# Will this change to a Trainium2 kernel pass its check?

The kernel runs 3 model parts in a row (persimmon, moonl, qwen317) on the 8 cores of one Trainium2 chip. It is written with Tile and Bass and kept as a source tree under src/, which a build step joins into one file. The check builds it, runs it in the instruction-level simulator with the race detector on, and compares the outputs with a reference. The source before the change passes.

## The change

~~~diff
--- a/src/common/exchange.py
+++ b/src/common/exchange.py
@@ -36,27 +36,35 @@
         for lo, hi, tile in chunks:
             last = ex.gather(tile[:], own[:, lo * n : hi * n])
     return chunks, last
-def to_rank0(ctx, stream, slot, mine, whole, behind=None, then=lambda: None):
+def to_rank0(ctx, stream, pieces, whole, behind=None, then=lambda: None):
     tc = ctx.tc
     with tc.collective(replica_groups=GROUP, shared_outs=[whole], sems=1, stream=stream) as cc:
         (got,) = cc.sems
         for arm in tc.SwitchCoreId([mybir.EngineType.Pool], n=128):
-            rank = arm.logical % CORES
+            rank, sent = arm.logical % CORES, []
             if rank:
                 peer = get_cc_xor_peer_info(arm.logical, rank)
-                send = cc.remote_dma(slot(rank), mine, remote_sem=got, pid=peer.peer_pid, routing_id=peer.peer_routing_id,
-                                     dma_engine_mask=peer.peer_dma_mask)
+                for slot, mine in pieces:
+                    sent.append(cc.remote_dma(slot(rank), mine, remote_sem=got, pid=peer.peer_pid, routing_id=peer.peer_routing_id,
+                                              dma_engine_mask=peer.peer_dma_mask))
             else:
                 total = sum(bin(get_cc_xor_peer_info(arm.logical + r, r).peer_dma_mask).count("1") for r in range(1, CORES))
                 cc.wait_entry_barrier(synchronizes=[whole])
-                send = ctx.nc.gpsimd.dma_start(out=slot(0), in_=mine)
-                cc.wait_inc(got, total, acquire=[whole])
+                for slot, mine in pieces:
+                    sent.append(ctx.nc.gpsimd.dma_start(out=slot(0), in_=mine))
+                cc.wait_inc(got, total * len(pieces), acquire=[whole])
                 then()
-            if behind is not None:
+            for send in sent if behind is not None else ():
                 order.after(ctx, send, behind, "others have the DMA engines")
-def publish(ctx, n, mine, tiles, behind):
-    whole = ctx.nc.dram_tensor(f"whole_{n}", [tiles, CORES, OWN, mine.shape[-1]], BF)
+def publish(ctx, name, n, y, blocks, behind=None):
+    count = sum(hi - lo for lo, hi in blocks)
+    whole, at, pieces, stores = ctx.nc.dram_tensor(f"whole_{name}", [count, CORES, OWN, y.shape[-1]], BF), 0, [], []
+    for lo, hi in blocks:
+        part = whole[at : at + hi - lo]
+        one = hi - lo == 1
+        pieces.append((lambda rank, part=part, one=one: part[0, rank] if one else part[:, rank], y[OWN * lo : OWN * hi, :]))
+        stores.append((ctx.outs[n][128 * lo : 128 * hi, :], part.rearrange("i r j f -> (i r j) f")))
+        at += hi - lo
     flat = whole[:, :, :, :].rearrange("i r j f -> (i r j) f")
-    to_rank0(ctx, f"publish_{n}", lambda rank: whole[:, rank, :, :], mine, flat, behind,
-             lambda: ctx.nc.gpsimd.dma_start(out=ctx.outs[n][:, :], in_=flat))
+    to_rank0(ctx, f"publish_{name}", pieces, flat, behind, lambda: [ctx.nc.gpsimd.dma_start(out=out, in_=in_) for out, in_ in stores])
 
--- a/src/common/places.py
+++ b/src/common/places.py
@@ -40,16 +40,16 @@
     "m_mixT": (2, A + 30), "m_one": (1 / 32, *(A + 55 + i / 32 for i in range(16))), "m_sq": (1, A + 38),
     "m_x3": (6, A + 32), "m_n3": (3, A + 39), "m_h3": (2, A + 42), "m_h3_all": (7.5, W + 88.5, W + 91, W + 96),
     "m_hid": (5, A + 44), "m_th": (1.25, A + 10, A + 11.25), "m_gate": (1.25, A + 12.5, A + 13.75),
-    "m_part": (3, A + 55, A + 58), "m_arrived": (3, A, A + 3, A + 6, A + 16, A + 19), "m_y1": (3, W + 116),
+    "m_part": (3, A + 55, A + 58, W + 103.5, W + 88.5), "m_arrived": (3, A, A + 3, A + 6, A + 16, A + 19), "m_y1": (3, W + 116),
 }
 QWEN = {
     "k_past": (4, A + 10, W + 106.5, W + 84, W + 110.5), "v_past": (16, W),
     "q_kT": (8, W + 16, A + 24), "q_w_qkv": (16, W + 60), "q_w_o": (8, W + 76),
     "q_sums": (1 / 32, A + 61), "q_sq": (1, A + 22.5), "q_n": (4, W + 119), "q_hT_own": (0.5, W + 123), "q_hT": (4, W + 24),
     "q_h": (4, W + 31), "q_part": (1, W + 35), "q_arrived": (8, W + 36), "q_y2": (1, W + 44), "q_one": (0.125, W + 45),
-    "q_qk": (1, W + 45.125), "q_u": (1, W + 46.125), "q_t": (1, W + 47.125), "q_sq2": (1, W + 48.125), "q_qkv": (0.75, W + 49.125),
-    "q_qm": (1, W + 50), "q_p": (1, W + 51), "q_pT": (1, W + 52), "q_dot": (0.5, W + 53), "q_fresh": (0.0625, W + 53.5),
-    "q_mix": (0.125, W + 53.625),
+    "q_qk": (1, W + 45.125), "q_u": (1, W + 46.125), "q_t": (1, W + 28), "q_sq2": (1, W + 29), "q_qkv": (0.75, W + 30),
+    "q_qm": (1, A + 10), "q_p": (1, A + 11), "q_pT": (1, A + 12), "q_dot": (0.5, A + 13), "q_fresh": (0.0625, A + 13.5),
+    "q_mix": (0.125, A + 13.625),
 }
 PLACES = CONST | PERSIMMON | MOONL | QWEN
 
--- a/src/moonl/down.py
+++ b/src/moonl/down.py
@@ -1,12 +1,17 @@
 from src.common.arena import Banks
 from src.common.exchange import Exchange
 from src.common.pipeline import Pipeline
-from src.common.types import ALU, BF, ENGINES, F32, OWN, P
+from src.common.types import ALU, BF, F32, OWN, P
 from src.moonl import config as c
-ORDER = (4, 0, 1, 2, 3)
-def tile(ctx, plan, i, pipe, ring):
-    nc, part, banks = ctx.nc, ctx.tile("m_part", [P, c.WIDTH], BF), [ring.next([P, 512], F32) for _ in range(c.WIDTH // 512)]
-    with pipe.section() as s:
+FIRST = c.TILES - 1
+def begin(ctx, plan):
+    plan.arrived = {i: ctx.tile("m_arrived", [P, c.WIDTH], BF) for i in range(c.TILES)}
+    plan.y, plan.parts = ctx.tile("m_y1", [c.MY_TOKENS, c.WIDTH], BF), {}
+    plan.pipe, plan.ring, plan.sums = Pipeline(ctx, "m_down"), Banks(ctx, "m_down", (0, 1, 2)), Banks(ctx, "m_sum", [6])
+def tile(ctx, plan, i):
+    nc, part = ctx.nc, ctx.tile("m_part", [P, c.WIDTH], BF)
+    banks = [plan.ring.next([P, 512], F32) for _ in range(c.WIDTH // 512)]
+    with plan.pipe.section() as s:
         for a, y in enumerate(banks):
             cols = slice(512 * a, 512 * a + 512)
             for k in range(c.HT):
@@ -17,35 +22,18 @@
             s.add(engine, nc.scalar.mul(part[:, cols], y[:], 0.5) if engine == "act" else nc.vector.tensor_scalar_mul(part[:, cols], y[:], 0.5))
         s.finish([plan.hid, plan.w_down], "full")
         s.finish([part, *banks], "act", "dve")
-    return part
-def collect(ctx, plan, tiles, ring, chunks=range(c.WIDTH // 512), done=None):
-    n = c.MY_TOKENS
-    lo, hi = OWN * min(tiles), OWN * (max(tiles) + 1)
-    for a in (512 * k for k in chunks):
-        y = ring.next([n, 512], F32)
+    plan.parts[i] = part
+def send(ctx, plan, stream, tiles):
+    with Exchange(ctx, [plan.arrived[i][:] for i in tiles], stream) as ex:
+        for i in tiles:
+            ex.scatter(plan.arrived[i][:], plan.parts[i][:], "R (S j) f -> S (R j) f", j=OWN)
+def collect(ctx, plan, tiles, done=lambda a: None):
+    n, lo, hi = c.MY_TOKENS, 32 * (OWN * min(tiles) // 32), OWN * (max(tiles) + 1)
+    for a in range(0, c.WIDTH, 512):
+        y = plan.sums.next([n, 512], F32)
         for t, i in enumerate(tiles):
             ctx.nc.tensor.matmul(y[:], ctx.const.pick_i[:, i, :n], plan.arrived[i][:, a : a + 512], start=t == 0,
                                  stop=t == len(tiles) - 1)
         ctx.nc.vector.tensor_tensor(plan.y[lo:hi, a : a + 512], y[lo:hi, :], plan.x3[lo:hi, a : a + 512], ALU.add)
-        if done:
-            done(a // 512)
-def run(ctx, plan, squares, normed, send):
-    plan.arrived = {i: ctx.tile("m_arrived", [P, c.WIDTH], BF) for i in ORDER}
-    plan.y = ctx.tile("m_y1", [c.MY_TOKENS, c.WIDTH], BF)
-    pipe, ring, sums = Pipeline(ctx, "m_down"), Banks(ctx, "m_down", range(6)), Banks(ctx, "m_sum", [6])
-    def scatter(ex, i, part):
-        ex.scatter(plan.arrived[i][:], part[:], "R (S j) f -> S (R j) f", j=OWN)
-    first, *rest = ORDER
-    with ctx.tc.manual_schedule(engines=ENGINES):
-        with Exchange(ctx, [plan.arrived[first][:]], "m_first") as ex:
-            scatter(ex, first, tile(ctx, plan, first, pipe, ring))
-        parts = [tile(ctx, plan, rest[0], pipe, ring)]
-        collect(ctx, plan, [first], sums, done=squares)
-        normed()
-        parts.append(tile(ctx, plan, rest[1], pipe, ring))
-        send()
-        with Exchange(ctx, [plan.arrived[i][:] for i in rest], "m_down") as ex:
-            for n, i in enumerate(rest):
-                scatter(ex, i, parts[n] if n < 2 else tile(ctx, plan, i, pipe, ring))
-    return [lambda k=k: collect(ctx, plan, rest, sums, (k,)) for k in range(c.WIDTH // 512)]
+        done(a // 512)
 
--- a/src/qwen317/attention.py
+++ b/src/qwen317/attention.py
@@ -8,7 +8,7 @@
     nc.tensor.transpose(ps[:], plan.qkv[:, 0, :], ctx.const.ident[:])
     qm = ctx.tile("q_qm", [P, c.BATCH, c.PAIR], BF)
     nc.vector.tensor_tensor(qm[:], ps[:, : c.PAIR].unsqueeze(1).broadcast_to([P, c.BATCH, c.PAIR]), plan.of_batch[:], ALU.mult)
-    s = Banks(ctx, "q_s", [1]).next([c.ROWS, c.PAST], F32)
+    s = Banks(ctx, "q_s", [4]).next([c.ROWS, c.PAST], F32)
     for b in range(c.BATCH):
         g = b % c.GROUPS
         nc.tensor.matmul(s[32 * g : 32 * g + 32, :], qm[:, b, :], plan.kT[b // 8][:, b % 8, :], start=b < c.GROUPS,
--- a/src/qwen317/out.py
+++ b/src/qwen317/out.py
@@ -17,7 +17,7 @@
                              start=False, stop=d == 1)
     part = ctx.tile("q_part", [P, 512], BF)
     nc.scalar.copy(part[:], ps[:])
-    exchange.to_rank0(ctx, "out", lambda r: plan.parts[:, r, :], part[:], plan.parts[:])
+    exchange.to_rank0(ctx, "out", [(lambda r: plan.parts[:, r, :], part[:])], plan.parts[:])
 def store(ctx, plan):
     nc = ctx.nc
     y = Banks(ctx, "q_y2", [0]).next([P, 512], F32)
--- a/src/schedule.py
+++ b/src/schedule.py
@@ -2,7 +2,6 @@
 from src.common.arena import Banks
 from src.common.types import ENGINES
 from src.moonl import attention as m_attention
-from src.moonl import config as m
 from src.moonl import down as m_down
 from src.moonl import latent
 from src.moonl import loads as m_loads
@@ -79,35 +78,42 @@
     ctx.stream.hold(plan.hg_arrived)
     q_loads.values(ctx, after)
     m_up.run(ctx, plan)
-    exchange.publish(ctx, 0, plan.y0[:], p.TILES, plan.hg_arrived)
+    exchange.publish(ctx, "0", 0, plan.y0, [(0, p.TILES)], plan.hg_arrived)
     ctx.stage()
+    return lambda: [q_loads.turn_keys(ctx, after, quarter, keys[quarter], Banks(ctx, "kT", [5, 7])) for quarter in (2, 3)]
+def moonl_ends_and_qwen(ctx, before, plan, turn_keys):
     ctx.const.log_and_exp(ctx)
-    def normed():
-        take.normed(ctx, after, plan.y)
-        for quarter in (2, 3):
-            q_loads.turn_keys(ctx, after, quarter, keys[quarter], Banks(ctx, "kT", [7]))
-    sums = m_down.run(ctx, plan, lambda a: take.squares(ctx, after, plan.y, a), normed, lambda: take.send(ctx, after))
-    ctx.stage()
-    return sums
-def qwen(ctx, before, plan, sums):
+    m_down.begin(ctx, before)
     with ctx.tc.manual_schedule(engines=ENGINES):
+        m_down.tile(ctx, before, m_down.FIRST)
+        m_down.send(ctx, before, "m_first", (m_down.FIRST,))
+        m_down.tile(ctx, before, 0)
+        m_down.collect(ctx, before, (m_down.FIRST,), lambda a: take.squares(ctx, plan, before.y, a))
+        take.normed(ctx, plan, before.y)
+        m_down.tile(ctx, before, 1)
+        take.send(ctx, plan)
+        m_down.send(ctx, before, "m_down", (0, 1))
+        turn_keys()
         out.begin(ctx, plan, before.y)
         take.copies(ctx, plan)
         ps = q_heads.project(ctx, plan)
-        sums[0]()
+        m_down.tile(ctx, before, 2)
         q_heads.norm_and_turn(ctx, plan, ps)
-        sums[1]()
         s = q_attention.scores(ctx, plan)
-        sums[2]()
+        m_down.tile(ctx, before, 3)
+        m_down.send(ctx, before, "m_down_2", (2, 3))
+        m_down.collect(ctx, before, (0, 1))
         q_attention.softmax(ctx, plan, s)
         q_attention.mix(ctx, plan)
         out.send(ctx, plan)
-        warm.pe(ctx, 14, plan.w_o[:, 0, :512])
+        warm.pe(ctx, 6, plan.w_o[:, 0, :512])
+        m_down.collect(ctx, before, (2, 3))
         out.store(ctx, plan)
-    exchange.publish(ctx, 1, before.y[:], m.TILES, plan.arrived)
+    exchange.publish(ctx, "1_a", 1, before.y, [(0, 2), (4, 5)])
+    exchange.publish(ctx, "1_b", 1, before.y, [(2, 4)])
 def run(ctx):
     first, second = Persimmon(), Moonl()
     finish, third = persimmon(ctx, first, second)
-    sums = moonl(ctx, second, third, finish)
-    qwen(ctx, second, third, sums)
+    turn_keys = moonl(ctx, second, third, finish)
+    moonl_ends_and_qwen(ctx, second, third, turn_keys)
 
~~~

## Review

The change moves tiles in places.py, splits the m_down exchange in two and reworks publish. The question here is which byte ranges places.py gives every tile and how A and W are defined.

~~~text
$ cat -n src/common/places.py | sed -n '1,70p'
1	SBUF_KB = 207.5
2	W, A = 16.5, 145.0
3	def _const(byte, size):
4	    return (size / 1024, byte / 1024)
5	CONST = {
6	    "ident": _const(0, 256), "mask": _const(256, 256), "ones": _const(512, 256), "pick": _const(768, 32),
7	    "vec": _const(800, 480), "eps": (32 / 1024, 1280 / 1024, 1312 / 1024), "own16": _const(1344, 32), "own": _const(1376, 192),
8	    "source": _const(9248, 64), "vec_rows": _const(1632, 256), "vec_raw": _const(1888, 256), "pick_i": _const(2848, 1152),
9	    "stats": (160 / 1024, *((2144 + 160 * i) / 1024 for i in range(4))),
10	    "rows": _const(4000, 4096),
11	    "x_own": _const(8096, 4096),
12	    "q_raw": _const(8096, 1024), "own_row": _const(9120, 64), "head": _const(9184, 32), "head_block": _const(9216, 32),
13	    "table": _const(12192, 3072), "swing": _const(15264, 1536),
14	    "m_turn_k": _const(12192, 512), "m_turn_q": _const(12704, 512), "m_cs": _const(13216, 256),
15	    "q_table": _const(13472, 2048), "of_batch": _const(15520, 1024),
16	}
17	PERSIMMON = {
18	    "w_qkv_in": (24, W + 24), "w_qkv": (24, W),
19	    "w_o": (16, *(W + 24 + 16 * a for a in range(4))),
20	    "w_up": (16, *(W + 88.5 + 16 * m for m in range(2))),
21	    "w_down": (8, W, W + 8, W + 16, W + 120.5),
22	    "h": (24, A), "b_qkv": (1.5, A + 59.5), "bias": (1.5, W + 124.5), "moments": (1 / 32, A + 56.5), "first_moments": (1 / 32, A + 56.625, A + 56.6875), "all_moments": (1 / 4, A + 56.75), "x_mine": (4, A + 47), "b_col": (1, A + 57),
23	    "x": (4, *(W + 88.5 + 4 * i for i in range(6))), "n1": (4, *(W + 112.5 + 4 * i for i in range(3))),
24	    "qT": (6, A + 24), "kT": (3, A + 30), "v": (3, A + 33), "sq": (2, A + 36), "qn": (2, A + 38, A + 40), "turned": (1, A + 42, A + 43),
25	    "tmp": (2, A + 44), "p": (1.5, A + 47, A + 48.5, A + 50), "pT": (1.5, A + 51.5, A + 53, A + 54.5),
26	    "one": (1 / 32, *(A + 56 + i / 32 for i in range(16))), "mix_out": (3, A + 56.5), "mix_in": (3, A + 59.5),
27	    "cs": (0.5, A + 46), "gains": (0.5, A + 46.5),
28	    "x1": (8, A + 24), "n2": (4, A + 32), "h2": (3, A + 36), "h2_all": (9, A, A + 3, A + 9, A + 15),
29	    "hid": (12, A + 39), "relu": (1.5, A + 51, A + 52.5, A + 54), "y0": (4, A + 51),
30	    "part": (6, A + 56, A + 32), "arrived": (6, *(A + 6 * a for a in range(4))),
31	}
32	MOONL = {
33	    "m_w_q": (54, W + 24), "m_w_kv": (10.5, W + 78),
34	    "m_w_lift": (18, W + 88.5), "m_w_kT": (9, W + 106.5),
35	    "m_w_o": (12, W, W + 12, A + 39),
36	    "m_w_gu": (24, W + 24), "m_w_down": (12, W + 48),
37	    "m_n1": (3, W + 115.5), "m_h": (2, W + 118.5), "m_lat_own": (1, W + 120.5), "m_lat": (5, A), "m_latT": (5, A + 5),
38	    "m_qT": (2, A + 10), "m_rot": (1.5, A + 12), "m_t1": (3, A + 13.5), "m_t2": (3, W + 121.5), "m_rotT": (1, W + 124.5),
39	    "m_qL": (5.75, A + 32), "m_p": (1.25, A + 56, A + 57.25, A + 58.5), "m_pT": (2, A + 18, A + 20), "m_mixL": (5.75, A + 24),
40	    "m_mixT": (2, A + 30), "m_one": (1 / 32, *(A + 55 + i / 32 for i in range(16))), "m_sq": (1, A + 38),
41	    "m_x3": (6, A + 32), "m_n3": (3, A + 39), "m_h3": (2, A + 42), "m_h3_all": (7.5, W + 88.5, W + 91, W + 96),
42	    "m_hid": (5, A + 44), "m_th": (1.25, A + 10, A + 11.25), "m_gate": (1.25, A + 12.5, A + 13.75),
43	    "m_part": (3, A + 55, A + 58), "m_arrived": (3, A, A + 3, A + 6, A + 16, A + 19), "m_y1": (3, W + 116),
44	}
45	QWEN = {
46	    "k_past": (4, A + 10, W + 106.5, W + 84, W + 110.5), "v_past": (16, W),
47	    "q_kT": (8, W + 16, A + 24), "q_w_qkv": (16, W + 60), "q_w_o": (8, W + 76),
48	    "q_sums": (1 / 32, A + 61), "q_sq": (1, A + 22.5), "q_n": (4, W + 119), "q_hT_own": (0.5, W + 123), "q_hT": (4, W + 24),
49	    "q_h": (4, W + 31), "q_part": (1, W + 35), "q_arrived": (8, W + 36), "q_y2": (1, W + 44), "q_one": (0.125, W + 45),
50	    "q_qk": (1, W + 45.125), "q_u": (1, W + 46.125), "q_t": (1, W + 47.125), "q_sq2": (1, W + 48.125), "q_qkv": (0.75, W + 49.125),
51	    "q_qm": (1, W + 50), "q_p": (1, W + 51), "q_pT": (1, W + 52), "q_dot": (0.5, W + 53), "q_fresh": (0.0625, W + 53.5),
52	    "q_mix": (0.125, W + 53.625),
53	}
54	PLACES = CONST | PERSIMMON | MOONL | QWEN
~~~

In the old source, places.py line 2 sets W to 16.5 and A to 145, and m_w_down lies at W+48 for 12, beside q_w_qkv at W+60. The question here is how the tile allocator of src/ uses these places.

~~~text
$ cat -n src/common/arena.py | sed -n '1,80p'
1	from contextlib import ExitStack
2	from src.common.places import PLACES, SBUF_KB
3	KB = 1024
4	BANK = 2 * KB
5	SIZE = {"bfloat16": 2, "float32": 4}
6	class Arena:
7	    def __init__(self, tc):
8	        self.stack, self.count, self.turns = ExitStack(), 0, {}
9	        self.sb = self.stack.enter_context(tc.sbuf_pool(name="arena", bufs=1))
10	        self.ps = self.stack.enter_context(tc.psum_pool(name="banks", bufs=1))
11	    def _tag(self, name):
12	        self.count += 1
13	        return f"{name}_{self.count}"
14	    def tile(self, name, shape, dtype):
15	        size, *slots = PLACES[name]
16	        turn = self.turns[name] = self.turns.get(name, -1) + 1
17	        offset, need = int(slots[turn % len(slots)] * KB), SIZE[dtype.name]
18	        for n in shape[1:]:
19	            need *= n
20	        assert need <= size * KB and offset + need <= SBUF_KB * KB and offset % 32 == 0, (name, need, size, offset)
21	        return self.sb.tile(shape, dtype, name=name, tag=self._tag(name), offset=offset)
22	    def bank(self, name, shape, dtype, bank):
23	        return self.ps.tile(shape, dtype, name=name, tag=self._tag(name), offset=bank * BANK)
24	    def close(self):
25	        self.stack.close()
26	class Banks:
27	    def __init__(self, ctx, name, banks):
28	        self.mem, self.name, self.banks, self.turn = ctx.mem, name, list(banks), 0
29	    def next(self, shape, dtype):
30	        bank = self.banks[self.turn % len(self.banks)]
31	        self.turn += 1
32	        return self.mem.bank(self.name, shape, dtype, bank)
~~~

arena.py places SBUF tiles (line 21) and PSUM tiles (line 23) at fixed offsets. Hazards to decide: PSUM banks shared by m_down, q_s, kT and qwen tiles; SBUF overlaps. The question is which banks src/ assigns.

~~~text
$ grep -rnE 'Banks\(|\.bank\(' src
src/qwen317/attention.py:7:    ps = Banks(ctx, "q_qT", [5]).next([P, c.ROWS], BF)
src/qwen317/attention.py:11:    s = Banks(ctx, "q_s", [1]).next([c.ROWS, c.PAST], F32)
src/qwen317/attention.py:33:    ps, pT = Banks(ctx, "q_pT", [7]).next([P, c.ST, c.ROWS], BF), ctx.tile("q_pT", [P, c.ST, c.ROWS], BF)
src/qwen317/attention.py:37:    out = Banks(ctx, "q_mix", [5]).next([P, 2, c.BATCH], F32)
src/qwen317/take.py:21:    spread, ps = plan.n[OWN, :].rearrange("t (p k) -> t k p", k=c.KT), Banks(ctx, "q_hT", [7]).next([P, c.KT, c.BATCH], BF)
src/qwen317/heads.py:6:    ps = Banks(ctx, "q_qkv", [4]).next([c.ROWS, 4, c.HEAD], F32)
src/qwen317/out.py:7:    plan.part_ps, plan.parts = Banks(ctx, "q_o", [3]).next([P, 512], F32), ctx.tile("q_arrived", [P, CORES, 512], BF)
src/qwen317/out.py:23:    y = Banks(ctx, "q_y2", [0]).next([P, 512], F32)
src/moonl/latent.py:22:    turn.with_gain(ctx, Banks(ctx, "m_turn", [6, 7]), plan.n1, lambda k: plan.h[:, k, :], "moonl_g_a")
src/moonl/latent.py:25:    ps = Banks(ctx, "m_kv", [0]).next([n, c.LAT + c.ROT], F32)
src/moonl/latent.py:39:    plan.latT, ring = ctx.tile("m_latT", [P, c.LT + 1, c.TOKENS], BF), Banks(ctx, "m_latT", [6, 7])
src/moonl/down.py:35:    pipe, ring, sums = Pipeline(ctx, "m_down"), Banks(ctx, "m_down", range(6)), Banks(ctx, "m_sum", [6])
src/moonl/query.py:7:    plan.qT, ring = ctx.tile("m_qT", [P, c.HEADS, n], BF), Banks(ctx, "m_q", [4, 5])
src/moonl/query.py:16:    rot, ring = ctx.tile("m_rot", [n, c.HEADS, c.ROT], BF), Banks(ctx, "m_rot", [1, 2])
src/moonl/query.py:26:    ps = Banks(ctx, "m_rotT", [3]).next([P, c.PAIRS, n], BF)
src/moonl/query.py:32:    plan.qL, ring = ctx.tile("m_qL", [P, c.LT, c.TILES, 2, c.PAIRS, 16], BF), Banks(ctx, "m_qL", [0, 1, 2, 4, 5])
src/moonl/up.py:9:    ring = Banks(ctx, "m_gu", range(2, 2 + RING))
src/moonl/attention.py:33:    one_bank, two_banks = Banks(ctx, "m_s", [0, 1, 2, 3]), Banks(ctx, "m_s2", [0, 2])
src/moonl/attention.py:34:    ps_t, ps_m, waiting, pTs = Banks(ctx, "m_pT", [4, 5]), Banks(ctx, "m_mix", [6, 7]), [], {}
src/moonl/attention.py:65:    plan.mixT, ring = ctx.tile("m_mixT", [P, c.HEADS, n], BF), Banks(ctx, "m_lift", [0, 2])
src/moonl/loads.py:41:    plan.w_kT, ring = ctx.tile("m_w_kT", [P, c.HEADS, c.LAT], BF), Banks(ctx, "m_kT", [7, 6])
src/moonl/oproj.py:10:    ring = Banks(ctx, "m_x3", [4, 5, 6])
src/moonl/oproj.py:36:    turn.with_gain(ctx, Banks(ctx, "m_turn3", [0, 1]), rows, lambda k: own[:, k * n : k * n + n], "moonl_g_m", step=2)
src/schedule.py:74:    ring = Banks(ctx, "kT", [2, 3])
src/schedule.py:88:            q_loads.turn_keys(ctx, after, quarter, keys[quarter], Banks(ctx, "kT", [7]))
src/common/warm.py:5:    ps = Banks(ctx, "warm", [BANK]).next([P, 512], F32)
src/common/arena.py:32:        return self.mem.bank(self.name, shape, dtype, bank)
src/common/consts.py:60:        turned = ctx.mem.bank("vecT", [P, count], BF, 7)
src/persimmon/down.py:30:    pipe, ring, sums = Pipeline(ctx, "down"), Banks(ctx, "down", range(6)), Banks(ctx, "sum", [6])
src/persimmon/ln2.py:28:    own, ring = ctx.tile("h2", [P, c.KT * n], BF), Banks(ctx, "turn2", [6, 7])
src/persimmon/up.py:10:    ring = Banks(ctx, "up", range(RING))
src/persimmon/attention.py:33:    ps_qk, ps_v, ps_t, ps_m = (Banks(ctx, name, [bank]) for name, bank in (("qk", 0), ("v", 1), ("turn", 6), ("mix", 7)))
src/persimmon/attention.py:34:    one_bank, two_banks, ps_ln = Banks(ctx, "s", [2, 3, 4]), Banks(ctx, "s2", [2, 4]), Banks(ctx, "ln1", [5])
src/persimmon/attention.py:35:    early, waiting, turned_p, turned, normed = Banks(ctx, "ln1", [2, 3, 4, 5]), [], [], {}, {}
src/persimmon/attention.py:62:        qkv.bias_rows(ctx, plan, Banks(ctx, "bias", [6, 7]))
src/persimmon/oproj.py:7:    ring, plan.x1_ps = Banks(ctx, "x1_ps", [0, 1, 2, 3]), []
~~~

The change replaces m_down.run by begin, tile, send and collect. The question for these lines is what the old down.py does with sections, hid, w_down and the parts.

~~~text
$ cat -n src/moonl/down.py | sed -n '1,60p'
1	from src.common.arena import Banks
2	from src.common.exchange import Exchange
3	from src.common.pipeline import Pipeline
4	from src.common.types import ALU, BF, ENGINES, F32, OWN, P
5	from src.moonl import config as c
6	ORDER = (4, 0, 1, 2, 3)
7	def tile(ctx, plan, i, pipe, ring):
8	    nc, part, banks = ctx.nc, ctx.tile("m_part", [P, c.WIDTH], BF), [ring.next([P, 512], F32) for _ in range(c.WIDTH // 512)]
9	    with pipe.section() as s:
10	        for a, y in enumerate(banks):
11	            cols = slice(512 * a, 512 * a + 512)
12	            for k in range(c.HT):
13	                last = nc.tensor.matmul(y[:], plan.hid[:, k, i].rearrange("p r j -> p (r j)"), plan.w_down[:, k, cols],
14	                                        start=k == 0, stop=k == c.HT - 1)
15	            engine = ("act", "dve")[(a + i) % 2]
16	            s.wait(engine, "full", s.add("full", last))
17	            s.add(engine, nc.scalar.mul(part[:, cols], y[:], 0.5) if engine == "act" else nc.vector.tensor_scalar_mul(part[:, cols], y[:], 0.5))
18	        s.finish([plan.hid, plan.w_down], "full")
19	        s.finish([part, *banks], "act", "dve")
20	    return part
21	def collect(ctx, plan, tiles, ring, chunks=range(c.WIDTH // 512), done=None):
22	    n = c.MY_TOKENS
23	    lo, hi = OWN * min(tiles), OWN * (max(tiles) + 1)
24	    for a in (512 * k for k in chunks):
25	        y = ring.next([n, 512], F32)
26	        for t, i in enumerate(tiles):
27	            ctx.nc.tensor.matmul(y[:], ctx.const.pick_i[:, i, :n], plan.arrived[i][:, a : a + 512], start=t == 0,
28	                                 stop=t == len(tiles) - 1)
29	        ctx.nc.vector.tensor_tensor(plan.y[lo:hi, a : a + 512], y[lo:hi, :], plan.x3[lo:hi, a : a + 512], ALU.add)
30	        if done:
31	            done(a // 512)
32	def run(ctx, plan, squares, normed, send):
33	    plan.arrived = {i: ctx.tile("m_arrived", [P, c.WIDTH], BF) for i in ORDER}
34	    plan.y = ctx.tile("m_y1", [c.MY_TOKENS, c.WIDTH], BF)
35	    pipe, ring, sums = Pipeline(ctx, "m_down"), Banks(ctx, "m_down", range(6)), Banks(ctx, "m_sum", [6])
36	    def scatter(ex, i, part):
37	        ex.scatter(plan.arrived[i][:], part[:], "R (S j) f -> S (R j) f", j=OWN)
38	    first, *rest = ORDER
39	    with ctx.tc.manual_schedule(engines=ENGINES):
40	        with Exchange(ctx, [plan.arrived[first][:]], "m_first") as ex:
41	            scatter(ex, first, tile(ctx, plan, first, pipe, ring))
42	        parts = [tile(ctx, plan, rest[0], pipe, ring)]
43	        collect(ctx, plan, [first], sums, done=squares)
44	        normed()
45	        parts.append(tile(ctx, plan, rest[1], pipe, ring))
46	        send()
47	        with Exchange(ctx, [plan.arrived[i][:] for i in rest], "m_down") as ex:
48	            for n, i in enumerate(rest):
49	                scatter(ex, i, parts[n] if n < 2 else tile(ctx, plan, i, pipe, ring))
50	    return [lambda k=k: collect(ctx, plan, rest, sums, (k,)) for k in range(c.WIDTH // 512)]
~~~

The change rewrites to_rank0 and publish and leaves Exchange alone. The question for these lines is how exchange.py opens collectives, streams and semaphores.

~~~text
$ cat -n src/common/exchange.py | sed -n '1,65p'
1	from concourse import mybir
2	from concourse.replica_groups import get_cc_xor_peer_info
3	from src.common import order
4	from src.common.types import BF, CORES, GROUP, OWN, P
5	class Exchange:
6	    def __init__(self, ctx, outs, stream):
7	        self.ctx = ctx
8	        self.block = ctx.tc.collective(replica_groups=GROUP, shared_outs=outs, sems=len(outs), stream=stream)
9	    def __enter__(self):
10	        self.handle, self.sent = self.block.__enter__(), 0
11	        return self
12	    def __exit__(self, *error):
13	        return self.block.__exit__(*error)
14	    def _send(self, out, in_, **pattern):
15	        cc, sem = self.handle, self.handle.sems[self.sent]
16	        self.sent += 1
17	        inc = cc.remote_dma_broadcast_einops(out, in_, remote_sem=sem, **pattern)
18	        self.trigger = cc.last_trigger
19	        return cc.wait_inc(sem, inc, acquire=[out])
20	    def gather(self, out, in_, pattern="R p f -> S p R f", **sizes):
21	        return self._send(out, in_, repeat=pattern, sizes=sizes or None)
22	    def scatter(self, out, in_, pattern="R p S f -> S p R f", **sizes):
23	        return self._send(out, in_, rearrange=pattern, sizes=sizes or None)
24	def gather(ctx, stream, out, in_, pattern="R p f -> S p R f", **sizes):
25	    with Exchange(ctx, [out], stream) as ex:
26	        wait = ex.gather(out, in_, pattern, **sizes)
27	    ctx.trigger = ex.trigger
28	    return wait
29	def scatter(ctx, stream, out, in_, pattern="R p S f -> S p R f", **sizes):
30	    with Exchange(ctx, [out], stream) as ex:
31	        return ex.scatter(out, in_, pattern, **sizes)
32	def gather_chunks(ctx, stream, place, own, n, counts):
33	    cuts = [sum(counts[:k]) for k in range(len(counts) + 1)]
34	    chunks = [(lo, hi, ctx.tile(place, [P, CORES, (hi - lo) * n], BF)) for lo, hi in zip(cuts, cuts[1:])]
35	    with Exchange(ctx, [tile[:] for _, _, tile in chunks], stream) as ex:
36	        for lo, hi, tile in chunks:
37	            last = ex.gather(tile[:], own[:, lo * n : hi * n])
38	    return chunks, last
39	def to_rank0(ctx, stream, slot, mine, whole, behind=None, then=lambda: None):
40	    tc = ctx.tc
41	    with tc.collective(replica_groups=GROUP, shared_outs=[whole], sems=1, stream=stream) as cc:
42	        (got,) = cc.sems
43	        for arm in tc.SwitchCoreId([mybir.EngineType.Pool], n=128):
44	            rank = arm.logical % CORES
45	            if rank:
46	                peer = get_cc_xor_peer_info(arm.logical, rank)
47	                send = cc.remote_dma(slot(rank), mine, remote_sem=got, pid=peer.peer_pid, routing_id=peer.peer_routing_id,
48	                                     dma_engine_mask=peer.peer_dma_mask)
49	            else:
50	                total = sum(bin(get_cc_xor_peer_info(arm.logical + r, r).peer_dma_mask).count("1") for r in range(1, CORES))
51	                cc.wait_entry_barrier(synchronizes=[whole])
52	                send = ctx.nc.gpsimd.dma_start(out=slot(0), in_=mine)
53	                cc.wait_inc(got, total, acquire=[whole])
54	                then()
55	            if behind is not None:
56	                order.after(ctx, send, behind, "others have the DMA engines")
57	def publish(ctx, n, mine, tiles, behind):
58	    whole = ctx.nc.dram_tensor(f"whole_{n}", [tiles, CORES, OWN, mine.shape[-1]], BF)
59	    flat = whole[:, :, :, :].rearrange("i r j f -> (i r j) f")
60	    to_rank0(ctx, f"publish_{n}", lambda rank: whole[:, rank, :, :], mine, flat, behind,
61	             lambda: ctx.nc.gpsimd.dma_start(out=ctx.outs[n][:, :], in_=flat))
~~~

The change moves q_t, q_sq2 and q_qkv into W+28 to W+30.75 and keeps q_one, q_qk and q_u. The question for these lines is which tiles and banks heads.py of qwen317 uses.

~~~text
$ cat -n src/qwen317/heads.py | sed -n '1,75p'
1	from src.common import norms
2	from src.common.arena import Banks
3	from src.common.types import ACT, ALU, BF, F32
4	from src.qwen317 import config as c
5	def project(ctx, plan):
6	    ps = Banks(ctx, "q_qkv", [4]).next([c.ROWS, 4, c.HEAD], F32)
7	    for k in range(c.KT):
8	        ctx.nc.tensor.matmul(ps[:], plan.h[:, k, :], plan.w_qkv[:, k, :], start=k == 0, stop=k == c.KT - 1)
9	    return ps
10	def norm_and_turn(ctx, plan, ps):
11	    nc = ctx.nc
12	    one = plan.one = ctx.tile("q_one", [c.ROWS, 32], F32)
13	    qk, u, t, sq = (ctx.tile(name, [c.ROWS, 2, c.HEAD], F32) for name in ("q_qk", "q_u", "q_t", "q_sq2"))
14	    plan.qkv = ctx.tile("q_qkv", [c.ROWS, 3, c.HEAD], BF)
15	    nc.vector.tensor_scalar_mul(u[:, 0, :], ps[:, 1, :], plan.head[:, 1:2])
16	    nc.vector.scalar_tensor_tensor(qk[:, 0, :], ps[:, 0, :], plan.head[:, 0:1], u[:, 0, :], ALU.mult, ALU.add)
17	    nc.scalar.copy(qk[:, 1, :], ps[:, 2, :])
18	    for n in range(2):
19	        nc.scalar.activation(sq[:, n, :], qk[:, n, :], ACT.Square, accum_out=one[:, n : n + 1])
20	    norms.inverse_root(ctx, one[:, 2:4], one[:, 0:2], c.EPS, 1.0 / c.HEAD)
21	    nc.scalar.copy(plan.qkv[:, 2, :], ps[:, 3, :])
22	    nc.vector.tensor_tensor(u[:], qk[:], plan.table[:, :, 0, :], ALU.mult)
23	    for lo, other in ((0, 64), (64, 0)):
24	        nc.vector.tensor_tensor(t[:, :, lo : lo + 64], qk[:, :, other : other + 64], plan.table[:, :, 1, lo : lo + 64], ALU.mult)
25	    nc.vector.tensor_tensor(u[:], u[:], t[:], ALU.add)
26	    for n in range(2):
27	        nc.vector.tensor_scalar_mul(plan.qkv[:, n, :], u[:, n, :], one[:, 2 + n : 3 + n])
~~~

The change moves q_s from bank 1 to bank 4. The question for these lines is which tiles and banks attention.py of qwen317 uses, and in which order.

~~~text
$ cat -n src/qwen317/attention.py | sed -n '1,75p'
1	from src.common import evac
2	from src.common.arena import Banks
3	from src.common.types import ACT, ALU, AX, BF, F32, P
4	from src.qwen317 import config as c
5	def scores(ctx, plan):
6	    nc, one = ctx.nc, plan.one
7	    ps = Banks(ctx, "q_qT", [5]).next([P, c.ROWS], BF)
8	    nc.tensor.transpose(ps[:], plan.qkv[:, 0, :], ctx.const.ident[:])
9	    qm = ctx.tile("q_qm", [P, c.BATCH, c.PAIR], BF)
10	    nc.vector.tensor_tensor(qm[:], ps[:, : c.PAIR].unsqueeze(1).broadcast_to([P, c.BATCH, c.PAIR]), plan.of_batch[:], ALU.mult)
11	    s = Banks(ctx, "q_s", [1]).next([c.ROWS, c.PAST], F32)
12	    for b in range(c.BATCH):
13	        g = b % c.GROUPS
14	        nc.tensor.matmul(s[32 * g : 32 * g + 32, :], qm[:, b, :], plan.kT[b // 8][:, b % 8, :], start=b < c.GROUPS,
15	                         stop=b >= c.BATCH - c.GROUPS)
16	    dot = ctx.tile("q_dot", [c.ROWS, c.HEAD], F32)
17	    nc.vector.tensor_tensor(dot[:], plan.qkv[:, 0, :], plan.qkv[:, 1, :], ALU.mult)
18	    nc.vector.reduce_sum(one[:, 12:13], dot[:], axis=AX.X)
19	    return s
20	def softmax(ctx, plan, s):
21	    nc, one = ctx.nc, plan.one
22	    plan.p, plan.fresh = ctx.tile("q_p", [c.ROWS, c.PAST], BF), ctx.tile("q_fresh", [c.ROWS, c.PAIR], BF)
23	    nc.vector.reduce_max(one[:, 13:14], s[:], axis=AX.X)
24	    nc.vector.tensor_scalar(one[:, 14:15], one[:, 13:14], one[:, 12:13], -1.0, ALU.max, ALU.mult)
25	    nc.scalar.activation(plan.p[:], s[:], ACT.Exp, bias=one[:, 14:15], scale=1.0, accum_out=one[:, 15:16])
26	    nc.scalar.activation(one[:, 16:17], one[:, 12:13], ACT.Exp, bias=one[:, 14:15], scale=1.0)
27	    nc.vector.tensor_tensor(one[:, 17:18], one[:, 15:16], one[:, 16:17], ALU.add)
28	    nc.vector.reciprocal(one[:, 18:19], one[:, 17:18])
29	    nc.vector.tensor_scalar_mul(plan.p[:], plan.p[:], one[:, 18:19])
30	    nc.vector.tensor_scalar(plan.fresh[:], plan.own_row[:], one[:, 16:17], one[:, 18:19], ALU.mult, ALU.mult)
31	def mix(ctx, plan):
32	    nc = ctx.nc
33	    ps, pT = Banks(ctx, "q_pT", [7]).next([P, c.ST, c.ROWS], BF), ctx.tile("q_pT", [P, c.ST, c.ROWS], BF)
34	    for k in range(c.ST):
35	        nc.tensor.transpose(ps[:, k, :], plan.p[:, 128 * k : 128 * k + 128], ctx.const.ident[:])
36	    evac.copy(ctx, pT[:], ps[:])
37	    out = Banks(ctx, "q_mix", [5]).next([P, 2, c.BATCH], F32)
38	    nc.tensor.matmul(out[:].rearrange("p d b -> p (d b)"), plan.qkv[:, 2, :], plan.fresh[:], start=True, stop=False)
39	    by_head = pT[:].rearrange("p k (g d b) -> p k g d b", g=c.GROUPS, d=2)
40	    for b in range(c.BATCH):
41	        for k in range(c.ST):
42	            nc.tensor.matmul(out[:, :, b], plan.v_past[:, b, k, :], by_head[:, k, b % c.GROUPS, :, b], start=False,
43	                             stop=b == c.BATCH - 1 and k == c.ST - 1)
44	    plan.mix = ctx.tile("q_mix", [P, 3 * c.BATCH], BF)
45	    nc.gpsimd.memset(plan.mix[:, c.PAIR :], 0.0)
46	    evac.copy(ctx, plan.mix[:, : c.PAIR], out[:].rearrange("p d b -> p (d b)"))
~~~

The grep and reads showed banks and tiles: q_y2 uses bank 0, q_qkv bank 4, q_mix and q_qT bank 5, m_sum bank 6, q_pT and q_hT bank 7, q_o bank 3. The question is what pipeline.py does with sections, finish and waits.

~~~text
$ grep -rnE . src/common/pipeline.py
1:ENGINE = {"act": "scalar", "dve": "vector"}
2:class Pipeline:
3:    def __init__(self, ctx, name, counters=("full", "act", "dve")):
4:        self.ctx, self.name, self.sections = ctx, name, 0
5:        self.sem = {c: ctx.tc.alloc_semaphore(f"{name}_{c}") for c in counters}
6:    def section(self):
7:        self.sections += 1
8:        return Section(self)
9:class Section:
10:    def __init__(self, pipe):
11:        self.nc, self.sem, self.done = pipe.ctx.nc, pipe.sem, {}
12:        self.count = dict.fromkeys(pipe.sem, 0)
13:        self.guard = pipe.ctx.tc.tile_critical(name=f"{pipe.name}_{pipe.sections}", done=self.done)
14:    def __enter__(self):
15:        self.guard.__enter__()
16:        return self
17:    def __exit__(self, *error):
18:        return self.guard.__exit__(*error)
19:    def add(self, counter, instruction):
20:        instruction.then_inc(self.sem[counter], 1)
21:        self.count[counter] += 1
22:        return self.count[counter]
23:    def wait(self, engine, counter, count):
24:        if count > 0:
25:            getattr(self.nc, ENGINE.get(engine, engine)).wait_ge(self.sem[counter], count)
26:    def finish(self, tiles, *counters):
27:        for c in counters:
28:            if self.count[c]:
29:                self.done.setdefault((self.sem[c], self.count[c]), []).extend(tiles)
~~~

pipeline.py line 12 starts each section's counts at zero on semaphores allocated once. The question is which pages in docs/ explain critical sections and manual schedules.

~~~text
$ grep -rnE 'tile_critical|stream=|manual_schedule|shared_outs|entry barrier' docs
(library or docs, not printed)
~~~

The docs grep pointed to 02-tile.md lines 118 to 194 for critical sections and manual schedules. The question is what guards semaphores and tiles of consecutive sections with done, as in pipeline.py.

~~~text
$ cat -n docs/trainium-docs/programming-models/02-tile.md | sed -n '116,194p'
(library or docs, not printed)
~~~

The docs say section values count from entry and later work on done tiles waits. The question is which engines ENGINES lists.

~~~text
$ grep -rnE 'ENGINES|hold|behind|engine|queue|if |stream=|tile_pool|reuse' src/common
src/common/turn.py:5:    spread = rows.rearrange("t (p k) -> t k p", k=apart) if apart else None
src/common/turn.py:8:        block = spread[:, k, :] if apart else rows[:, 128 * k : 128 * k + 128]
src/common/turn.py:17:            if bias is None:
src/common/stream.py:7:        self.ctx, self.behind, self.count = ctx, None, 0
src/common/stream.py:9:    def hold(self, wait):
src/common/stream.py:10:        self.behind = wait
src/common/stream.py:17:        if self.behind is not None:
src/common/stream.py:18:            tc.add_manual_dep(section, self.behind.ins.name, _SYNC, reason="the exchange has the DMA engines")
src/common/stream.py:20:        source, view = weight.rearrange(order, p=P), tile if view is None else view
src/common/stream.py:24:def small(ctx, out, in_, queue="scalar"):
src/common/stream.py:25:    return getattr(ctx.nc, queue).dma_start(out=out, in_=in_)
src/common/order.py:4:def behind(ctx, later, earlier, reason):
src/common/evac.py:4:    act = ctx.turn() if on is None else on == "act"
src/common/evac.py:5:    if act:
src/common/evac.py:6:        if scale is None:
src/common/evac.py:10:    elif scale is None:
src/common/evac.py:15:    act = ctx.turn() if on is None else on == "act"
src/common/evac.py:16:    if act:
src/common/consts.py:21:    def _load(self, ctx, vectors, queue):
src/common/consts.py:24:            small(ctx, self.raw[:, self.at[name] : self.at[name] + n], ctx.ins[name].rearrange("(p k) -> p k", p=P), queue)
src/common/consts.py:38:    def rest(self, ctx, behind):
src/common/consts.py:51:            order.behind(ctx, op, behind, "GpSimd sends first")
src/common/exchange.py:8:        self.block = ctx.tc.collective(replica_groups=GROUP, shared_outs=outs, sems=len(outs), stream=stream)
src/common/exchange.py:39:def to_rank0(ctx, stream, slot, mine, whole, behind=None, then=lambda: None):
src/common/exchange.py:41:    with tc.collective(replica_groups=GROUP, shared_outs=[whole], sems=1, stream=stream) as cc:
src/common/exchange.py:45:            if rank:
src/common/exchange.py:48:                                     dma_engine_mask=peer.peer_dma_mask)
src/common/exchange.py:55:            if behind is not None:
src/common/exchange.py:56:                order.after(ctx, send, behind, "others have the DMA engines")
src/common/exchange.py:57:def publish(ctx, n, mine, tiles, behind):
src/common/exchange.py:60:    to_rank0(ctx, f"publish_{n}", lambda rank: whole[:, rank, :, :], mine, flat, behind,
src/common/types.py:7:ENGINES = {mybir.EngineType.PE, mybir.EngineType.Activation, mybir.EngineType.DVE}
src/common/pipeline.py:23:    def wait(self, engine, counter, count):
src/common/pipeline.py:24:        if count > 0:
src/common/pipeline.py:25:            getattr(self.nc, ENGINE.get(engine, engine)).wait_ge(self.sem[counter], count)
src/common/pipeline.py:28:            if self.count[c]:
~~~

The question for these lines of moonl/up.py is when m_th and m_gate are last used, since q_qm and others now lie at A+10 to A+13.75.

~~~text
$ cat -n src/moonl/up.py | sed -n '1,50p'
1	from src.common.arena import Banks
2	from src.common.pipeline import Pipeline
3	from src.common.types import ACT, ALU, BF, CORES, F32, OWN, P
4	from src.moonl import config as c
5	RING, SLOTS = 6, 2
6	def run(ctx, plan):
7	    nc, n = ctx.nc, c.MY_TOKENS
8	    plan.hid = ctx.tile("m_hid", [P, c.HT, c.TILES, CORES, OWN], BF)
9	    ring = Banks(ctx, "m_gu", range(2, 2 + RING))
10	    banks = [ring.next([P, 4, n], F32) for _ in range(RING)]
11	    ths, gates = ([ctx.tile(name, [P, 4, n], F32) for _ in range(SLOTS)] for name in ("m_th", "m_gate"))
12	    with Pipeline(ctx, "m_up", ("full", "act", "mid", "dve")).section() as s:
13	        begun = 0
14	        for m in range(c.HT):
15	            ys = {}
16	            for half in range(2):
17	                for part in range(2):
18	                    s.wait("tensor", "dve", (begun - RING) // 2 + 1)
19	                    ys[half, part] = banks[begun % RING]
20	                    begun += 1
21	            step = 1 if m == 0 else len(plan.hg)
22	            for first in range(0, len(plan.hg), step):
23	                for (half, part), y in ys.items():
24	                    for lo, hi, h in plan.hg[first : first + step]:
25	                        h4 = h[:].rearrange("p r (k t) -> p r k t", t=n)
26	                        for k in range(lo, hi):
27	                            last = nc.tensor.matmul(y[:], plan.w_gu[:, part, k, 128 * m : 128 * m + 128],
28	                                                    h4[:, 4 * half : 4 * half + 4, k - lo, :], start=k == 0, stop=k == c.KT - 1)
29	                    if hi == c.KT:
30	                        full = s.add("full", last)
31	                        _finish(ctx, plan, s, m, half, part, y, full, ths, gates)
32	        s.finish([plan.w_gu, *(h for _, _, h in plan.hg)], "full")
33	        s.finish([plan.hid, *banks, *ths, *gates], "dve")
34	def _finish(ctx, plan, s, m, half, part, y, full, ths, gates):
35	    nc, pair = ctx.nc, s.count["dve"]
36	    th, gate = ths[pair % SLOTS], gates[pair % SLOTS]
37	    if part == 0:
38	        s.wait("act", "full", full)
39	        s.wait("act", "dve", pair - SLOTS + 1)
40	        s.wait("dve", "act", s.add("act", nc.scalar.activation(th[:], y[:], ACT.Tanh, scale=0.5)))
41	        s.add("mid", nc.vector.scalar_tensor_tensor(gate[:], th[:], 1.0, y[:], ALU.add, ALU.mult))
42	        return
43	    out = plan.hid[:, m, :, 4 * half : 4 * half + 4, :].rearrange("p i r j -> p r i j")
44	    g4, u4 = (t.rearrange("p r (i j) -> p r i j", j=OWN) for t in (gate[:], y[:]))
45	    s.wait("dve", "full", full)
46	    s.wait("dve", "mid", s.count["mid"])
47	    for a in range(4):
48	        last = nc.vector.tensor_tensor(out[:, a], g4[:, a], u4[:, a], ALU.mult)
49	    s.add("dve", last)
~~~

ENGINES in types.py line 7 holds PE, Activation and DVE, so Pool order is left to Tile. The m_up section lists its users as done, which frees A+10 to A+15.

## Verdict

1. The change splits the m_down exchange, interleaves its tiles with qwen and publishes y in two collectives.
2. SBUF: m_w_down (W+48 to W+60) now lives beside qwen. q_one, q_qk and q_u end at W+47.125. q_t, q_sq2 and q_qkv fill W+28 to W+30.75, between q_hT and q_h at W+31. q_qm to q_mix fill A+10 to A+13.75, between m_arrived slots ending at A+9 and starting at A+16. The new m_part places end at W+106.5 and W+91.5, clear of k_past.
3. PSUM: m_down uses 0, 1, 2; q_o 3; q_qkv then q_s 4; kT, q_qT, q_mix 5; m_sum 6; bank 7 is used in turn. q_s follows the last q_qkv reader; q_y2 takes bank 0 after the last m_down tile.
4. Sections: pipeline.py counts from zero, but Tile adds the entry count and finish lists part, banks, hid and w_down, so reuse waits.
5. Order: PE, Activation and DVE keep one written order; each collect follows its send, so likely no cycle. Pool is scheduled by Tile; that schedule was not seen, open with small weight.
6. Counts: rank 0 waits for total times the pieces. Rows 0:32, 64:80 and 32:64 match their output rows.
7. The weightiest risk is a cycle with Pool; it likely does not fire.

Forecast: passes.

## The check

~~~text
tile_stack_persimmon_moonl_qwen317.py: 44 modules, 1574 lines
Relative error of output 0 in the simulator: 3.826e-03
Relative error of output 1 in the simulator: 5.262e-03
Relative error of output 2 in the simulator: 5.652e-03
1 passed
~~~

## What the pass rests on

The check passed with relative errors of 3.826e-03, 5.262e-03 and 5.652e-03, so the forecast answer was right. The pass does not show which choice carries it. This run asks what happens when q_t alone returns to W+47.125, where its last 0.125 reaches into m_w_down at W+48.

The new place of q_t at W+28 keeps it off m_w_down, which the changed order still reads in the m_down tile written after norm_and_turn. At W+47.125 with size 1, q_t ends at W+48.125 and shares bytes with m_w_down, which starts at W+48. The DVE write of q_t should then wait for the release of m_w_down, while the matmuls that release it stand on PE behind the scores, which need the DVE result. The build should find a cycle.

~~~diff
--- a/src/common/places.py
+++ b/src/common/places.py
@@ -47,7 +47,7 @@
     "q_kT": (8, W + 16, A + 24), "q_w_qkv": (16, W + 60), "q_w_o": (8, W + 76),
     "q_sums": (1 / 32, A + 61), "q_sq": (1, A + 22.5), "q_n": (4, W + 119), "q_hT_own": (0.5, W + 123), "q_hT": (4, W + 24),
     "q_h": (4, W + 31), "q_part": (1, W + 35), "q_arrived": (8, W + 36), "q_y2": (1, W + 44), "q_one": (0.125, W + 45),
-    "q_qk": (1, W + 45.125), "q_u": (1, W + 46.125), "q_t": (1, W + 28), "q_sq2": (1, W + 29), "q_qkv": (0.75, W + 30),
+    "q_qk": (1, W + 45.125), "q_u": (1, W + 46.125), "q_t": (1, W + 47.125), "q_sq2": (1, W + 29), "q_qkv": (0.75, W + 30),
     "q_qm": (1, A + 10), "q_p": (1, A + 11), "q_pT": (1, A + 12), "q_dot": (0.5, A + 13), "q_fresh": (0.0625, A + 13.5),
     "q_mix": (0.125, A + 13.625),
 }
~~~

Likely a deadlock from Tile's scheduler at the build: q_t should wait for the release of m_w_down, whose last matmuls stand behind the scores on PE. The 8 cores should not run.

~~~text
tile_stack_persimmon_moonl_qwen317.py: 44 modules, 1574 lines
E   concourse.bass_interp.DeadlockException: Deadlock detected!
E   Tile q_t_4150 (needed by I-4162, InstTensorTensor from src/qwen317/heads.py:24) is waiting for a slot of tag 'q_t_545' of pool 'arena' (bufs=1); live tiles on the bytes of that tag's free slots: m_w_down_2890.
E   If tiles on the same bytes must be live at the same time, give one of them other bytes, for example with offset= or a larger ring window.
Core 0 deadlocked waiting for tile slot q_t_4150 (space=SB, bytes=131072, tag=Some("q_t_545_arena_95")) in I-4162
(cores stuck: [0]; every core's waits and its program are in check.log)
1 failed
~~~

## Why

In the changed schedule.py, m_down tile 3, which reads m_w_down at W+48, is written after norm_and_turn and scores. In places.py, q_t moves from W+47.125 to W+28, off those bytes. Putting q_t alone back stopped Tile's scheduler at the build: q_t, needed by heads.py line 24, waited for a slot while m_w_down was live. The two runs bear out q_t's place; they do not isolate the other moved tiles, the banks, the section counts or the increments in to_rank0. In these kernels, q_t sharing bytes with m_w_down held in the source before the change, where all five m_down tiles were written before norm_and_turn, and failed with the last m_down tile written after it; that later order held with q_t at W+28.

Read before the verdict: src/common/places.py:1-70, src/common/arena.py:1-80, src/moonl/down.py:1-60, src/common/exchange.py:1-65, src/qwen317/heads.py:1-75, src/qwen317/attention.py:1-75, docs/trainium-docs/programming-models/02-tile.md:116-194, src/moonl/up.py:1-50.
